# Will this change to a Trainium2 kernel pass its check?

The kernel runs 3 model parts in a row (retnet, hunyuan, clip) on the 8 cores of one Trainium2 chip. It is written with Tile and Bass and kept as a source tree under src/, which a build step joins into one file. The check builds it, runs it in the instruction-level simulator with the race detector on, and compares the outputs with a reference. The source before the change passes.

## The change

~~~diff
--- a/src/common/memory.py
+++ b/src/common/memory.py
@@ -137,7 +137,7 @@
 hunyuan.bup    7
 hunyuan.up     0 1 2 3 4 5
 hunyuan.x2     6 7
-hunyuan.warm   6 7 2 6
+hunyuan.warm   6 7 6 6 7 2
 
 clip.mm        0 1 2
 clip.s         3 4
--- a/src/hunyuan/config.py
+++ b/src/hunyuan/config.py
@@ -26,9 +26,9 @@
 S00 S01 S02 warm3 R0 S10 S11 S12 E00 R1 M200 E01 M210 M201 E02 M211 M202 E10 M212 E11 V00 R2 M300 E12 V01 M310 M301
 E20 M311 V02 M302 E21 M312 V10 V11 R3 E22 V12 X0 E30 V20 E31 V21 E32 V22 V30 V31 V32 X1
 """
-ORDER_OUTPUT = "text kv0 kn0 kv1 kn1 vecs gateo base mix0 warm3 mix1 gain share open o0 o4 o8"
+ORDER_OUTPUT = "text kv0 kn0 kv1 kn1 vecs gateo base warm2 mix0 warm5 mix1 gain share open o0 o4 o8"
 ORDER_CROSS = """
-cq0 bco cq1 cn0 cs0 cq2 cn1 cs1 cq3 cn2 ct0 late cs2 cv0 cn3 ct1 cs3 cv1 ct2 modx land tx0 cv2 ct3
+cq0 bco cq1 cn0 cs0 cq2 cn1 cs1 cq3 cn2 ct0 late cs2 cv0 cn3 ct1 cs3 cv1 ct2 modx land warm2 tx0 cv2 ct3
 modf co0 cv3 tx5 co5 tx8 warm1 co8
 """
 PARTS = {0: 5, 5: 8, 8: KT}
--- a/src/hunyuan/layer.py
+++ b/src/hunyuan/layer.py
@@ -19,7 +19,7 @@
     plan_wqkv, square,
 )
 from src.hunyuan.mod import (
-    mod_finish, mod_matvec, silu_cond, spread_qkv_bias, turn_early_vectors, turn_head_vectors, turn_vectors,
+    Matvec, mod_finish, mod_matvec, silu_cond, spread_qkv_bias, turn_early_vectors, turn_head_vectors, turn_vectors,
 )
 from src.hunyuan.output import o_group, residual_base, share_own_rows, turn_mix
 from src.hunyuan.plan import (
@@ -57,6 +57,14 @@
     part = L.keep("part_" + name, [P, every.shape[2]])
     mod_matvec(L, pieces, cols, part[:])
     block.share(every[:], part[:], name)
+def modulate_first(L, n):
+    if n == 0:
+        L.first_mod = Matvec(L, L.wm01, [slice(t, D, KT) for t in range(KT)])
+    L.first_mod.part(n)
+    if n + 1 == L.first_mod.parts:
+        part = L.keep("part_mod01", [P, L.m01.shape[2]])
+        L.first_mod.total(part[:])
+        L.before.block.share(L.m01[:], part[:], "mod01")
 def finish_first(L, _):
     L.mod01 = L.keep("mod01", [P, 22])
     mod_finish(L, L.m01[:], L.mod01[:], L.b01[:])
@@ -79,7 +87,7 @@
     "w": first_weights, "small": small_loads, "wo": second_weights, "sq": first_square, "store": store_early, "begin": begin, "heads": lambda L, _: head_tiles(L), "tables": begin_norm, "cond": lambda L, _: silu_cond(L),
     "early": lambda L, _: turn_early_vectors(L), "bias": lambda L, _: spread_qkv_bias(L),
     "gains": lambda L, _: turn_head_vectors(L),
-    "mod": lambda L, _: modulate(L, L.wm01, [slice(t, D, KT) for t in range(KT)], L.before.block, L.m01, "mod01"),
+    "mod": modulate_first,
     "finish": finish_first, "mo": ln_moments, "rs": ln_rstd, "apply": ln_apply,
     "turn": turn_tiles, "qkv": qkv_matmul, "norm": qkv_norm, "own": share_own_rows, "index": read_index,
     "modo": lambda L: modulate(L, L.wm2, COLS[0:KT], L.heads_block, L.m2, "mod2"), "qk": qk_turn, "max": early_max,
--- a/src/hunyuan/mod.py
+++ b/src/hunyuan/mod.py
@@ -20,14 +20,26 @@
 def two_parts(L, out, v):
     L.nc.vector.tensor_copy(out[:, :, 0], v)
     L.nc.vector.tensor_tensor(out[:, :, 1], v, out[:, :, 0], ALU.subtract)
+class Matvec:
+    def __init__(self, L, pieces, cols):
+        self.L, self.pieces, self.cols = L, pieces, cols
+        self.ps = L.bank("mod", [P, len(pieces) * len(cols), 2])
+    @property
+    def parts(self):
+        return 2 * len(self.pieces)
+    def part(self, n):
+        (k, i), cols = divmod(n, len(self.pieces)), self.cols
+        height = (128, 48)[k]
+        products(self.L, [(self.ps[:, i * len(cols) + j, :], self.pieces[i][k][:, c], self.L.sil[0:height, k, :], n + j == 0, k == 1)
+                          for j, c in enumerate(cols)])
+    def total(self, out):
+        self.L.nc.vector.tensor_reduce(out, self.ps[:], AXX, ALU.add)
 @scoped
-def mod_matvec(L, pieces, cols, part):
-    n = len(cols)
-    ps = L.bank("mod", [P, len(pieces) * n, 2])
-    for k, height in ((0, 128), (1, 48)):
-        products(L, [(ps[:, i * n + j, :], w[k][:, c], L.sil[0:height, k, :], i + j + k == 0, k == 1)
-                     for i, w in enumerate(pieces) for j, c in enumerate(cols)])
-    L.nc.vector.tensor_reduce(part, ps[:], AXX, ALU.add)
+def mod_matvec(L, pieces, cols, out):
+    matvec = Matvec(L, pieces, cols)
+    for n in range(matvec.parts):
+        matvec.part(n)
+    matvec.total(out)
 def mod_finish(L, every, dst, bias):
     L.nc.vector.tensor_reduce(dst, every.rearrange("p r t -> p t r"), AXX, ALU.add)
     L.nc.vector.tensor_tensor(dst, dst, bias, ALU.add)
--- a/src/schedule.py
+++ b/src/schedule.py
@@ -5,8 +5,8 @@
 from src.hunyuan.plan import modulation_tiles
 from src.retnet import layer as retnet
 BETWEEN = """
-r:x3 h:w0 h:begin0 h:small0 h:sq0 r:D0 r:X5 r:x2 r:x4 r:x5 r:n2 r:U2 h:index h:cond0 r:D1 r:F0 r:t2 r:n3 h:mod0 r:U3 h:wo0 r:D2 r:F1 r:t3 r:n4
-h:mo0 r:U4 h:store0 h:heads0 h:early0 h:bias0 r:D3 h:gains0 r:F2 r:t4 r:n5 h:mo1 r:U5
+r:x3 h:w0 h:begin0 h:small0 h:sq0 r:D0 r:X5 r:x2 r:x4 r:x5 r:n2 r:U2 h:index h:cond0 r:D1 h:mod0 r:F0 r:t2 r:n3 r:U3
+h:mod1 h:wo0 r:D2 h:mod2 r:F1 r:t3 r:n4 h:mod3 h:mo0 r:U4 h:store0 h:heads0 h:early0 h:bias0 r:D3 h:gains0 r:F2 r:t4 r:n5 h:mo1 r:U5
 """
 LAST = """
 h:store1 h:tables0 h:rs0 h:rs1 r:D4 h:apply0 h:apply1 r:t5 h:finish0 r:D5 r:F3 h:turn0 r:F4 h:mo2 h:rs2
~~~

## Review

The diff alters the hunyuan.warm line in src/common/memory.py, splits mod_matvec into a Matvec class, and issues its parts between other steps. The first question, from that hunk, is what the numbers on the hunyuan.warm line mean and which other names hold banks 6, 7 and 2.

~~~text
$ cat -n src/common/memory.py | sed -n '85,164p'
85	176992  7040   clip.heads            clip.start        clip.layers
86	184032  3200   clip.x                clip.start        clip.layers
87	187232  6400   clip.hid              clip.start        clip.layers
88	193888  5120   clip.koth             hunyuan.down      clip.layers
89	199520  7680   clip.y                clip.start        clip.layers
90	207200  4480   clip.norm2            clip.start        clip.layers
91	"""
92	BANKS = """
93	retnet.v       0 7 6 0 0 0
94	retnet.g       5 4 3 2 2 6
95	retnet.qk      2 1 2 6 1 3
96	retnet.pre     0 5
97	retnet.st      2 7 1 7 5 7 2 4
98	retnet.mix     0 4 5 3 4 1
99	retnet.mixT    5 3 4 6 6 0
100	retnet.o       1 7 5 7 6 7
101	retnet.x1      5 3 2 3 2 7
102	retnet.u       4 5
103	retnet.hidT    1 6 6 6 6 6
104	retnet.d       0 1 2 3
105	retnet.sum     7
106	
107	hunyuan.cond   7
108	hunyuan.mod    7 7 3
109	hunyuan.bqkv   6
110	hunyuan.heads  7
111	hunyuan.vec    6
112	hunyuan.turn   0 1 2
113	hunyuan.qk     3 4
114	hunyuan.v      5 6
115	hunyuan.turnqk 7
116	hunyuan.max    0 1 2 3 4 5 0 1 2 0 1 5
117	hunyuan.half   0 1
118	hunyuan.exp    2 4
119	hunyuan.row    7
120	hunyuan.pv     6
121	hunyuan.text   0 1
122	hunyuan.kv     4 5
123	hunyuan.textk  6
124	hunyuan.xown   1 2
125	hunyuan.mix    3
126	hunyuan.o      0 1 2
127	hunyuan.cq     0 1
128	hunyuan.cqn    2
129	hunyuan.cs     3 4 7 3 0 1 4 7
130	hunyuan.cturn  5
131	hunyuan.cpv    6
132	hunyuan.mix2   2
133	hunyuan.co     0 1 7
134	hunyuan.mean   3
135	hunyuan.var    4
136	hunyuan.gate   5
137	hunyuan.bup    7
138	hunyuan.up     0 1 2 3 4 5
139	hunyuan.x2     6 7
140	hunyuan.warm   6 7 2 6
141	
142	clip.mm        0 1 2
143	clip.s         3 4
144	clip.t         6 7 5
145	"""
146	AREAS = {name: (int(lo), int(size), STAGES.index(a), STAGES.index(b))
147	         for lo, size, name, a, b in (line.split() for line in PLAN.splitlines() if line)}
148	TURNS = {kind: [int(b) for b in banks] for kind, *banks in (line.split() for line in BANKS.splitlines() if line)}
149	def check():
150	    for name, (lo, size, a, b) in AREAS.items():
151	        assert 0 <= lo and lo + size <= END and lo % 32 == 0 and a <= b, name
152	        for other, (lo2, size2, a2, b2) in AREAS.items():
153	            apart = lo + size <= lo2 or lo2 + size2 <= lo or b < a2 or b2 < a
154	            assert other == name or apart, (name, other)
155	    assert all(0 <= b < 8 for banks in TURNS.values() for b in banks)
~~~

The lines did not show which rule picks an entry of a line, but TURNS at line 148 of src/common/memory.py turns each line into a bank list, and hunyuan.warm, hunyuan.mod (7 7 3), hunyuan.mix2 (2) and hunyuan.x2 (6 7) are among the lines that hold the banks in question. From TURNS and L.bank: where is a bank taken, and by whom?

~~~text
$ grep -rnE 'TURNS|def bank|\.bank\(|def scoped|@scoped|warm' src
src/retnet/start.py:3:from src.common.products import keep_warm, product, turn
src/retnet/start.py:13:    v, g = ([L.bank(kind, [P, DV]) for _ in FIRST] for kind in "vg")
src/retnet/start.py:14:    qk = [L.bank("qk", [P, 4, P]) for _ in range(2)]
src/retnet/start.py:110:        warm = lambda n: keep_warm(L, self.g[0], L.ones, n)
src/retnet/start.py:111:        warm(WARM[0])
src/retnet/start.py:113:        warm(WARM[1])
src/retnet/start.py:121:                warm(int(i))
src/retnet/start.py:139:        ps = L.bank("pre", [P, NB, P], BF)
src/retnet/project.py:10:            L.qk_ps[b] = L.bank("qk", [P, 4, P])
src/retnet/ffn.py:18:    ps = L.bank("x1", [P, NJ, P], BF)
src/retnet/ffn.py:39:    turn_strided(L, L.bank("hidT", [P, NE, P], BF), L.hid[b], NE, L.hidT[b])
src/retnet/retention.py:7:    L.st_ps[b] = [L.bank("st", [P, 4, P]) for _ in range(b // 4 + 1)]
src/retnet/retention.py:40:    turn_strided(L, L.bank("mixT", [P, NE, P], BF), L.mixg[b], NE, L.mixT[b])
src/hunyuan/cross.py:8:@scoped
src/hunyuan/cross.py:10:    acc = L.bank("cq", [P, 4, OWN])
src/hunyuan/cross.py:24:@scoped
src/hunyuan/cross.py:26:    ss = L.bank("cqn", [OWN, 4])
src/hunyuan/cross.py:30:@scoped
src/hunyuan/cross.py:34:        s = L.bank("cs", [OWN, 2, M_TXT])
src/hunyuan/cross.py:45:@scoped
src/hunyuan/cross.py:47:    tp = L.bank("cturn", [P, 8, OWN], BF)
src/hunyuan/cross.py:51:@scoped
src/hunyuan/cross.py:53:    pv, pt = L.bank("cpv", [OWN, 4, E + 1]), L.turned[g]
src/hunyuan/cross.py:58:@scoped
src/hunyuan/cross.py:60:    tp, m1 = L.bank("mix2", [P, 8, OWN], BF), PARTS[m0]
src/hunyuan/cross.py:63:@scoped
src/hunyuan/cross.py:67:        L.co_ps = [L.bank("co", [P, 4, OWN]) for _ in range(3)]
src/hunyuan/cross.py:75:@scoped
src/hunyuan/cross.py:77:    mean = L.bank("mean", [P, OWN])
src/hunyuan/cross.py:84:@scoped
src/hunyuan/cross.py:86:    var = L.bank("var", [P, OWN])
src/hunyuan/config.py:26:S00 S01 S02 warm3 R0 S10 S11 S12 E00 R1 M200 E01 M210 M201 E02 M211 M202 E10 M212 E11 V00 R2 M300 E12 V01 M310 M301
src/hunyuan/config.py:29:ORDER_OUTPUT = "text kv0 kn0 kv1 kn1 vecs gateo base mix0 warm3 mix1 gain share open o0 o4 o8"
src/hunyuan/config.py:32:modf co0 cv3 tx5 co5 tx8 warm1 co8
src/hunyuan/output.py:9:@scoped
src/hunyuan/output.py:14:        tp = L.bank("xown", [P, 8, OWN], BF)
src/hunyuan/output.py:17:@scoped
src/hunyuan/output.py:19:    tp = L.bank("mix", [P, KT, HALF], BF)
src/hunyuan/output.py:23:@scoped
src/hunyuan/output.py:26:    acc = L.bank("o", [P, 4, OWN])
(122 lines in all)
~~~

The forty lines listed L.bank calls in retnet, cross.py and output.py, but were cut before src/common, layer.py and mod.py, so the release rule is not shown. From TURNS and L.bank, in src/common: where is the bank drawn?

~~~text
$ grep -rnE 'TURNS|def bank|def scoped|def keep_warm|def products|\.bank\(|turns|\.release|free' src/common
src/common/products.py:8:    ps = L.bank(kind, shape)
src/common/products.py:11:def products(m, sums):
src/common/products.py:25:def keep_warm(m, ps, const, n):
src/common/arena.py:1:from src.common.memory import AREAS, END, TURNS, check
src/common/arena.py:14:        self.serial, self.turns = 0, dict.fromkeys(TURNS, 0)
src/common/arena.py:21:    def bank(self, kind, shape, dtype):
src/common/arena.py:23:        turn, self.turns[kind] = self.turns[kind], self.turns[kind] + 1
src/common/arena.py:24:        bank, name = TURNS[kind][turn % len(TURNS[kind])], kind.replace(".", "_")
src/common/arena.py:60:    def bank(self, kind, shape, dtype=F32):
src/common/arena.py:61:        return self.arena.bank(f"{self.layer}.{kind}", shape, dtype)
src/common/order.py:16:def scoped(fn):
src/common/vectors.py:15:        ps = self.L.bank(kind, [128, -(-self.n // 32) * 32], BF)
src/common/memory.py:148:TURNS = {kind: [int(b) for b in banks] for kind, *banks in (line.split() for line in BANKS.splitlines() if line)}
src/common/memory.py:155:    assert all(0 <= b < 8 for banks in TURNS.values() for b in banks)
src/common/planner.py:4:        self, *ops, join=False, bank=None, banks=1, hold=None, keep=False, free=False, room=None, needs=(), sets=None,
src/common/planner.py:7:        self.ops, self.engine, self.join, self.keep, self.free = ops, ops[0][0], join, keep, free
src/common/planner.py:146:        for cell in cells + (self.holding[place].pop(0) if cost.free else []):
~~~

The listing of all of src stopped at src/hunyuan/output.py:26, so the warm callers of hunyuan's layer.py and plan.py are not yet shown. From warm2, warm5 and ORDER_CROSS in the diff: how does layer.py dispatch a warm step?

~~~text
$ grep -rnE 'keep_warm|"warm|ORDER_|BETWEEN|mod_matvec|wm01|\.sil\b|m01\b|def bank' src
src/retnet/config.py:28:ORDER_START = """
src/retnet/config.py:34:ORDER_EMPTY = "V0 G0 V1 G1 V2 G2"
src/retnet/config.py:35:ORDER_ATTN = """
src/retnet/config.py:42:ORDER_LAST_MIX = "pv5 ln5 o2 gate5 r2 T5"
src/retnet/config.py:43:ORDER_FFN = "O3 n0 X2 U0 X3 O4 t0 n1 U1 X4 O5 t1"
src/retnet/layer.py:5:from src.retnet.config import CW, EARLY, NB, NJ, ORDER_ATTN, ORDER_EMPTY, ORDER_FFN, ORDER_LAST_MIX
src/retnet/layer.py:37:    run(L, ORDER_EMPTY, STEPS)
src/retnet/layer.py:43:    run(L, ORDER_ATTN, STEPS)
src/retnet/layer.py:45:    run(L, ORDER_LAST_MIX, STEPS)
src/retnet/layer.py:55:    run(L, ORDER_FFN, STEPS)
src/retnet/start.py:3:from src.common.products import keep_warm, product, turn
src/retnet/start.py:8:    CW, DV, FIRST, GR, GRANULES, LATER, LATER_W, NB, NJ, ORDER_START, WARM, XPARTS,
src/retnet/start.py:110:        warm = lambda n: keep_warm(L, self.g[0], L.ones, n)
src/retnet/start.py:114:        for word in ORDER_START.split():
src/hunyuan/config.py:21:ORDER_QKV = """
src/hunyuan/config.py:25:ORDER_HEADS = """
src/hunyuan/config.py:29:ORDER_OUTPUT = "text kv0 kn0 kv1 kn1 vecs gateo base mix0 warm3 mix1 gain share open o0 o4 o8"
src/hunyuan/config.py:30:ORDER_CROSS = """
src/hunyuan/layer.py:9:from src.hunyuan.config import D, HT, KT, NT, ORDER_CROSS, ORDER_HEADS, ORDER_OUTPUT, ORDER_QKV, OWN, SL
src/hunyuan/layer.py:22:    mod_finish, mod_matvec, silu_cond, spread_qkv_bias, turn_early_vectors, turn_head_vectors, turn_vectors,
src/hunyuan/layer.py:52:    L.wm01, plan_m01 = plan_wmod(L, "w_mod01", 0, 22 * 128, pieces=2)
src/hunyuan/layer.py:53:    L.stream.load(plan_m01)
src/hunyuan/layer.py:58:    mod_matvec(L, pieces, cols, part[:])
src/hunyuan/layer.py:62:    mod_finish(L, L.m01[:], L.mod01[:], L.b01[:])
src/hunyuan/layer.py:82:    "mod": lambda L, _: modulate(L, L.wm01, [slice(t, D, KT) for t in range(KT)], L.before.block, L.m01, "mod01"),
src/hunyuan/layer.py:87:    "warm": lambda L, n: L.warm(n), "text": text_turn,
src/hunyuan/layer.py:107:    run(L, ORDER_QKV, STEPS)
src/hunyuan/layer.py:109:    run(L, ORDER_HEADS, STEPS)
src/hunyuan/layer.py:117:    run(L, ORDER_OUTPUT, STEPS)
src/hunyuan/layer.py:121:    run(L, ORDER_CROSS, STEPS)
src/hunyuan/plan.py:4:from src.common.products import keep_warm
src/hunyuan/plan.py:16:        keep_warm(self, self.bank("warm", [P, 512]), self.ones, n)
src/hunyuan/plan.py:18:    L.m01, L.m2, L.m345 = (L.keep(f"mall{n}", [P, 8, n]) for n in (22, 11, 33))
src/hunyuan/mod.py:12:    L.sil = L.keep("sil", [P, 2, 2], BF)
src/hunyuan/mod.py:19:    two_parts(L, L.sil, t[:])
src/hunyuan/mod.py:24:def mod_matvec(L, pieces, cols, part):
src/hunyuan/mod.py:28:        products(L, [(ps[:, i * n + j, :], w[k][:, c], L.sil[0:height, k, :], i + j + k == 0, k == 1)
src/hunyuan/mod.py:37:    L.nc.vector.tensor_copy(L.b01[:, 0:KT], L.bm01[:, 0, :])
src/hunyuan/mod.py:38:    L.nc.vector.tensor_scalar(L.b01[:, KT:22], L.bm01[:, 1, :], 1.0, None, ALU.add)
src/hunyuan/loads.py:46:    L.bm01 = L.take("bias_rows", "bm01", [P, 2, KT], BF)
(47 lines in all)
~~~

The grep on src/common showed that arena.py:23-24 draws a kind's banks in turn, one entry per call, and the last grep that plan.py:16 draws warm. What happens in arena.py when a second tile is drawn on an occupied bank?

~~~text
$ cat -n src/common/arena.py | sed -n '1,75p'
1	from src.common.memory import AREAS, END, TURNS, check
2	from src.common.names import BF, F32, U16
3	BANK = 2048
4	def width(shape, dtype):
5	    size = 2 if dtype in (BF, U16) else 4
6	    for n in shape[1:]:
7	        size *= n
8	    return -(-size // 32) * 32
9	class Arena:
10	    def __init__(self, tc, stack):
11	        check()
12	        self.sbuf = stack.enter_context(tc.sbuf_pool(name="arena", bufs=1))
13	        self.psum = stack.enter_context(tc.psum_pool(name="banks", bufs=1))
14	        self.serial, self.turns = 0, dict.fromkeys(TURNS, 0)
15	    def area(self, name):
16	        return Area(self, name, *AREAS[name][:2])
17	    def place(self, name, shape, dtype, offset):
18	        self.serial += 1
19	        assert offset + width(shape, dtype) <= END, name
20	        return self.sbuf.tile(shape, dtype, name=f"{name}_{self.serial}", offset=offset)
21	    def bank(self, kind, shape, dtype):
22	        self.serial += 1
23	        turn, self.turns[kind] = self.turns[kind], self.turns[kind] + 1
24	        bank, name = TURNS[kind][turn % len(TURNS[kind])], kind.replace(".", "_")
25	        return self.psum.tile(shape, dtype, name=f"{name}_{self.serial}", offset=BANK * bank)
26	class Area:
27	    def __init__(self, arena, name, start, size):
28	        self.arena, self.name, self.start, self.size = arena, name, start, size
29	        self.taken = 0
30	    def at(self, name, shape, dtype, offset=0):
31	        assert offset + width(shape, dtype) <= self.size, (self.name, name, offset, self.size)
32	        return self.arena.place(name, shape, dtype, self.start + offset)
33	    def take(self, name, shape, dtype):
34	        offset, self.taken = self.taken, self.taken + width(shape, dtype)
35	        return self.at(name, shape, dtype, offset)
36	    def ring(self, name, shape, dtype, n):
37	        offset, size = self.taken, width(shape, dtype)
38	        self.taken += n * size
39	        return Ring(self, name, [offset + k * size for k in range(n)], shape, dtype)
40	class Ring:
41	    def __init__(self, area, name, places, shape, dtype):
42	        self.area, self.name, self.places, self.shape, self.dtype, self.turn = area, name, places, shape, dtype, 0
43	    def next(self, shape=None):
44	        place, self.turn = self.places[self.turn % len(self.places)], self.turn + 1
45	        return self.area.at(self.name, shape or self.shape, self.dtype, place)
46	class Tenant:
47	    def __init__(self, arena, layer):
48	        self.arena, self.layer, self.areas = arena, layer, {}
49	    def area(self, name):
50	        full = name if name in AREAS else f"{self.layer}.{name}"
51	        if full not in self.areas:
52	            self.areas[full] = self.arena.area(full)
53	        return self.areas[full]
54	    def take(self, area, name, shape, dtype=F32):
55	        return self.area(area).take(name, shape, dtype)
56	    def at(self, area, name, shape, dtype=F32, offset=0):
57	        return self.area(area).at(name, shape, dtype, offset)
58	    def ring(self, area, name, shape, dtype, n):
59	        return self.area(area).ring(name, shape, dtype, n)
60	    def bank(self, kind, shape, dtype=F32):
61	        return self.arena.bank(f"{self.layer}.{kind}", shape, dtype)
~~~

The grep on src/common gave order.py:16 as the definition of scoped. From the @scoped line that the diff keeps on mod_matvec and omits from Matvec: what does scoped free at the end of a function?

~~~text
$ cat -n src/common/order.py | sed -n '1,50p'
1	from src.common.names import DATA
2	def run(L, order, steps):
3	    for word in order.split():
4	        name = word.rstrip("0123456789")
5	        steps[name](L, *map(int, word[len(name):]))
6	def weave(order, layers):
7	    for word in order.split():
8	        name, step = word.split(":")
9	        L, steps = layers[name]
10	        run(L, step, steps)
11	def chain(*steps):
12	    def all_of_them(L, *digits):
13	        for step in steps:
14	            step(L, *digits)
15	    return all_of_them
16	def scoped(fn):
17	    def step(L, *args, **kw):
18	        tag = fn.__name__ + "_".join(str(a) for a in args if isinstance(a, (int, str)))
19	        with L.nc.named_scope(tag):
20	            return fn(L, *args, **kw)
21	    return step
22	def after(m, later, earlier, reason="loads go between the exchanges"):
23	    m.tc.add_manual_dep(later.ins, earlier.ins.name, DATA, reason=reason)
24	def beside(m, later, earlier, reason="other quadrants of the PSUM bank"):
25	    m.tc.declare_no_dep(later.ins, earlier.ins, reason=reason)
26	def seen_by(engine, tiles):
27	    return engine.keepalive_nop([engine.lower_ap(t[:]) for t in tiles])
~~~

The grep located ORDER_QKV, ORDER_HEADS, ORDER_OUTPUT and ORDER_CROSS in src/hunyuan/config.py. From the diff's warm2 and warm5 hunks: in what order do the warm steps fall, how many are there, and which bank users stand around each?

~~~text
$ cat -n src/hunyuan/config.py | sed -n '1,40p'
1	from src.common.names import ALL_AXES, P
2	T, D, H, E = 768, 1408, 16, 88
3	KT = D // P
4	NT = T // P
5	M_TXT, D_TXT = 256, 1024
6	HID = 6144 // 8
7	HT = HID // P
8	SL = D // 8
9	OWN = T // 8
10	HALF = OWN // 2
11	SCALE = 0.106600358
12	EPS = 1e-6
13	def input_shard_spec():
14	    cols, rows, vec = (None, ALL_AXES), (ALL_AXES, None), (ALL_AXES,)
15	    return {
16	        "cond": cols, "w_mod": rows,
17	        "w_q": cols, "w_k": cols, "w_v": cols, "b_q": vec, "b_k": vec, "b_v": vec,
18	        "w_ck": cols, "w_cv": cols, "b_ck": vec, "b_cv": vec,
19	        "w_up": cols, "b_up": vec, "w_down": rows,
20	    }
21	ORDER_QKV = """
22	qk0 apply2 apply3 norm1 turn2 mo4 rs4 qkv2 apply4 qk1 mo5 rs5 norm2 qkv3 apply5 turn4 qk2 norm3
23	qkv4 norm4 own qkv5 qk3 norm5 max1 qk4 qk5 modo
24	"""
25	ORDER_HEADS = """
26	S00 S01 S02 warm3 R0 S10 S11 S12 E00 R1 M200 E01 M210 M201 E02 M211 M202 E10 M212 E11 V00 R2 M300 E12 V01 M310 M301
27	E20 M311 V02 M302 E21 M312 V10 V11 R3 E22 V12 X0 E30 V20 E31 V21 E32 V22 V30 V31 V32 X1
28	"""
29	ORDER_OUTPUT = "text kv0 kn0 kv1 kn1 vecs gateo base mix0 warm3 mix1 gain share open o0 o4 o8"
30	ORDER_CROSS = """
31	cq0 bco cq1 cn0 cs0 cq2 cn1 cs1 cq3 cn2 ct0 late cs2 cv0 cn3 ct1 cs3 cv1 ct2 modx land tx0 cv2 ct3
32	modf co0 cv3 tx5 co5 tx8 warm1 co8
33	"""
34	PARTS = {0: 5, 5: 8, 8: KT}
~~~

The grep located the start-of-layer steps in src/hunyuan/layer.py, among them the modulate lambda that the diff replaces. From those lines: which part does modulate write?

~~~text
$ cat -n src/hunyuan/layer.py | sed -n '36,115p'
36	    L.stream.load(plan_cond(L) + bias_rows(L) + head_rows(L))
37	def qkv_weights(L):
38	    L.stream.load(plan_wqkv(L))
39	def first_square(L, _):
40	    L.wo = square(L, {"w_o_first": EARLY, "w_o_mid": 1, "w_o_late": 3})
41	    L.stream.load(plan_o(L, slice(0, EARLY), cut=4), depth=3)
42	def store_early(L, tt):
43	    L.stream.hold([L.before.landed[tt + 1]])
44	    L.before.store(tt)
45	def second_weights(L, _):
46	    L.wm2, plan_m2 = plan_wmod(L, "w_mod2", 22 * 128, 11 * 128)
47	    L.stream.load(plan_m2)
48	def begin_norm(L, _):
49	    qkv_tiles(L)
50	    L.nc.scalar.preload_act_table_set("natural_log_exp_and_others")
51	def first_weights(L, _):
52	    L.wm01, plan_m01 = plan_wmod(L, "w_mod01", 0, 22 * 128, pieces=2)
53	    L.stream.load(plan_m01)
54	def read_index(L):
55	    L.m.index(L.nc.vector)
56	def modulate(L, pieces, cols, block, every, name):
57	    part = L.keep("part_" + name, [P, every.shape[2]])
58	    mod_matvec(L, pieces, cols, part[:])
59	    block.share(every[:], part[:], name)
60	def finish_first(L, _):
61	    L.mod01 = L.keep("mod01", [P, 22])
62	    mod_finish(L, L.m01[:], L.mod01[:], L.b01[:])
63	def finish_mod(L, every, a, b):
64	    mod_finish(L, every, L.modT[:, a * KT:b * KT], L.vec["b_mod"][:, a * KT:b * KT])
65	def output_bias(L):
66	    L.nc.vector.tensor_tensor(L.x1T[:], L.x1T[:], spread(L.vec["b_co"], OWN), ALU.add)
67	def loads_go_on(L):
68	    L.heads_block.all_sent("sent_keys", 1, [L.kc])
69	    L.stream.open_gate(L.gate, L.kc, L.nc.gpsimd)
70	    L.heads_block.all_sent("sent_values", 1, [L.vc])
71	def ffn_modulation(L):
72	    finish_mod(L, L.m345[:], 1, 4)
73	    split_gate(L)
74	    split_shift(L)
75	def land(L):
76	    own_tiles(L)
77	    L.cross_block = open_block(L, [*L.cAll, L.rall, L.x2tok], "first0 first1 second rstd x2tok")
78	STEPS = {
79	    "w": first_weights, "small": small_loads, "wo": second_weights, "sq": first_square, "store": store_early, "begin": begin, "heads": lambda L, _: head_tiles(L), "tables": begin_norm, "cond": lambda L, _: silu_cond(L),
80	    "early": lambda L, _: turn_early_vectors(L), "bias": lambda L, _: spread_qkv_bias(L),
81	    "gains": lambda L, _: turn_head_vectors(L),
82	    "mod": lambda L, _: modulate(L, L.wm01, [slice(t, D, KT) for t in range(KT)], L.before.block, L.m01, "mod01"),
83	    "finish": finish_first, "mo": ln_moments, "rs": ln_rstd, "apply": ln_apply,
84	    "turn": turn_tiles, "qkv": qkv_matmul, "norm": qkv_norm, "own": share_own_rows, "index": read_index,
85	    "modo": lambda L: modulate(L, L.wm2, COLS[0:KT], L.heads_block, L.m2, "mod2"), "qk": qk_turn, "max": early_max,
86	    "E": exp_scores, "V": weigh_values, "M": maxima, "S": last_max, "R": max_row, "X": send_mix,
87	    "warm": lambda L, n: L.warm(n), "text": text_turn,
88	    "kv": text_kv, "kn": text_norm, "vecs": turn_vectors, "gateo": lambda L: finish_mod(L, L.m2[:], 0, 1),
89	    "base": residual_base, "mix": turn_mix, "gain": text_gain, "share": text_share,
90	    "open": loads_go_on, "o": o_group,
91	    "cq": cq_group, "bco": output_bias, "cn": cq_norm, "cs": cross_scores, "ct": cross_turn, "late": lambda L: L.stream.later("w_up", plan_up(L), L.Vall),
92	    "cv": cross_values, "tx": turn_mix2, "co": co_part,
93	    "modx": lambda L: modulate(L, L.wm345, COLS[0:KT], L.heads_block, L.m345, "mod345"), "land": land, "modf": ffn_modulation,
94	}
95	def take_rows(L, handover, y):
96	    L.y, L.before = y, handover
97	def project(L):
98	    attention_tiles(L)
99	    exchanged_tiles(L)
100	    L.heads_block = open_block(
101	        L, [L.m2, L.m345, L.xown, L.Kall, L.Vall, *L.mixg], "mod2 mod345 xown keys values mix0 mix1 sent_keys sent_values")
102	    L.stream.hold([L.before.landed[NT - 1]])
103	    for tt in range(2, NT):
104	        L.before.store(tt)
105	    L.stream.prefetch("text", [plan_text(L), plan_late_vectors(L)])
106	    text_tiles(L)
107	    run(L, ORDER_QKV, STEPS)
108	def attention(L):
109	    run(L, ORDER_HEADS, STEPS)
110	    L.gate = L.stream.gate("keys_sent")
111	    L.wcq, L.wco = square(L, {"w_cq": 4, "w_cq_late": 2}), square(L, {"w_co": 6})
112	    plan_cq, plan_co = plan_square(L, L.wcq, "w_cq", cut=2), plan_square(L, L.wco, "w_co")
113	    L.wm345, plan_m345 = plan_wmod(L, "w_mod345", 33 * 128, 33 * 128, pieces=3)
114	    L.stream.prefetch("cross", [plan_o(L, slice(EARLY, None)), plan_cq, plan_co[:3], L.gate, plan_m345, plan_co[3:]])
115	def output(L):
~~~

Config lines 26, 29 and 32 gave HEADS warm3, OUTPUT warm3, CROSS warm1; scoped is a label and releases nothing. Hazards: warm entries landing on a live bank (co holds 0, 1, 7 around CROSS warm1), and mod on bank 7 from mod0 to mod3 under retnet steps. Who else draws warm, and where is co_ps drawn?

~~~text
$ grep -rnE '\.warm\b|def warm|keep_warm\(|co_ps|def co_part|def turn_mix2|m0 ==|if m1|def x2|"(co|bup|x2|up|cond)"' src/hunyuan
src/hunyuan/cross.py:59:def turn_mix2(L, m0):
src/hunyuan/cross.py:64:def co_part(L, k0):
src/hunyuan/cross.py:67:        L.co_ps = [L.bank("co", [P, 4, OWN]) for _ in range(3)]
src/hunyuan/cross.py:69:        n, acc = min(4, KT - g), L.co_ps[g // 4]
src/hunyuan/config.py:16:        "cond": cols, "w_mod": rows,
src/hunyuan/layer.py:79:    "w": first_weights, "small": small_loads, "wo": second_weights, "sq": first_square, "store": store_early, "begin": begin, "heads": lambda L, _: head_tiles(L), "tables": begin_norm, "cond": lambda L, _: silu_cond(L),
src/hunyuan/layer.py:87:    "warm": lambda L, n: L.warm(n), "text": text_turn,
src/hunyuan/layer.py:92:    "cv": cross_values, "tx": turn_mix2, "co": co_part,
src/hunyuan/layer.py:137:    L.warm(1)
src/hunyuan/plan.py:15:    def warm(self, n):
src/hunyuan/plan.py:16:        keep_warm(self, self.bank("warm", [P, 512]), self.ones, n)
src/hunyuan/plan.py:77:    L.part, L.u3 = ring("part", "part", [P, D], BF, 3), ring("up", "u3", [P, 8, HALF], F32, 3)
src/hunyuan/mod.py:8:    c = L.bank("cond", [P, 2])
src/hunyuan/ffn.py:14:    bps, L.bup = L.bank("bup", [P, HT, 2]), L.keep("bup", [P, HT])
src/hunyuan/ffn.py:44:        tp = L.bank("x2", [P, 8, 128], BF)
src/hunyuan/ffn.py:57:    ups = [L.bank("up", [P, 8, HALF]) for _ in range(HT)]
src/hunyuan/ffn.py:66:    _up_finish(L, summed(L, "up", [P, 8, HALF], [_up_term(L, 1, ht, kt) for kt in range(KT)]), 1, ht)
src/hunyuan/loads.py:7:    L.cond = L.keep("cond", [1, SL], BF)
src/hunyuan/loads.py:8:    return [Load(L.cond[:], L.ins["cond"][:, :], tile=L.cond)]
~~~

Warm is drawn by the warm steps and by layer.py:137. With arena.py:23-24, the changed list gives HEADS 6, OUTPUT 7 and 6, CROSS warm2 6 and warm1 7; co_ps comes from cross.py:67. Is the third co tile, on bank 7, still being written or read after CROSS warm1, in co8?

~~~text
$ cat -n src/hunyuan/cross.py | sed -n '28,92p'
28	        product(L, ss[:, i:i + 1], [(L.squared[g][:, i, :], L.ones[0:E, 0:1])])
29	    rsqrt_act(L, L.rq[:, 4 * g:4 * g + 4], ss[:], 1.0 / E, L.eps[0:OWN])
30	@scoped
31	def cross_scores(L, g):
32	    neg, sc = L.cneg.next(), []
33	    for i in range(0, 4, 2):
34	        s = L.bank("cs", [OWN, 2, M_TXT])
35	        for k in range(2):
36	            h = 4 * g + i + k
37	            product(L, s[:, k, :], [(L.qc[0:E, h, :], L.Kall[0:E, h // 2, h % 2, :])])
38	        negated_max(L, neg[:, i:i + 2], s[:])
39	        sc.append(s)
40	    L.nc.vector.tensor_tensor(neg[:], neg[:], L.rq[:, 4 * g:4 * g + 4], ALU.mult)
41	    p = L.weights[g] = L.p.next()
42	    for i in range(4):
43	        h = 4 * g + i
44	        exponents(L, p[:, i, :], sc[i // 2][:, i % 2, :], bias=neg[:, i:i + 1], scale=L.rq[:, h:h + 1])
45	@scoped
46	def cross_turn(L, g):
47	    tp = L.bank("cturn", [P, 8, OWN], BF)
48	    turn(L, [(tp[:, 2 * i + k, :], L.weights[g][:, i, 128 * k:128 * k + 128]) for i in range(4) for k in range(2)])
49	    L.turned[g] = L.cpt.next()
50	    L.nc.vector.tensor_copy(L.turned[g][:], tp[:])
51	@scoped
52	def cross_values(L, g):
53	    pv, pt = L.bank("cpv", [OWN, 4, E + 1]), L.turned[g]
54	    for i in range(4):
55	        h = 4 * g + i
56	        product(L, pv[:, i, :], [(pt[:, 2 * i + k, :], L.Vall[:, h // 2, k, h % 2, :]) for k in range(2)])
57	    weighted_means(L, L.mix2[:, 4 * g:4 * g + 4, :], pv, L.crec.next()[:], E)
58	@scoped
59	def turn_mix2(L, m0):
60	    tp, m1 = L.bank("mix2", [P, 8, OWN], BF), PARTS[m0]
61	    turn_blocks(L, tp, rows(L.mix2[:]), range(m0, m1))
62	    L.nc.vector.tensor_copy(L.mix2T[:, m0:m1, :], tp[:, 0:m1 - m0, :])
63	@scoped
64	def co_part(L, k0):
65	    k1 = PARTS[k0]
66	    if k0 == 0:
67	        L.co_ps = [L.bank("co", [P, 4, OWN]) for _ in range(3)]
68	    for g in range(0, KT, 4):
69	        n, acc = min(4, KT - g), L.co_ps[g // 4]
70	        products(L, [(acc[:, mm, :], L.wco.row(kt)[:, 128 * (g + mm):128 * (g + mm) + 128], L.mix2T[:, kt, :],
71	                      mm == 0 and kt == 0, kt == KT - 1) for mm in range(n) for kt in range(k0, k1)])
72	        if k1 == KT:
73	            L.nc.vector.tensor_tensor(L.x2T[:, g:g + n, :], acc[:, 0:n, :], L.x1T[:, g:g + n, :], ALU.add)
74	            L.nc.scalar.copy(L.x2b[:, g:g + n, :], L.x2T[:, g:g + n, :])
75	@scoped
76	def centre(L):
77	    mean = L.bank("mean", [P, OWN])
78	    feature_sum(L, mean[:], L.ones, [L.x2b[:, m, :] for m in range(KT)])
79	    for hf in range(2):
80	        ts = slice(HALF * hf, HALF * hf + HALF)
81	        centred(L, L.cT[:, hf, :, :], mean[:, ts].unsqueeze(1).to_broadcast([P, KT, HALF]), L.x2T[:, :, ts], D)
82	def squares(L):
83	    L.nc.vector.tensor_tensor(L.csq[:], L.cT[:], L.cT[:], ALU.mult)
84	@scoped
85	def deviation(L):
86	    var = L.bank("var", [P, OWN])
87	    feature_sum(L, var[:], L.ones, [L.csq[:, :, m, :] for m in range(KT)])
88	    rsqrt_act(L, L.rstd[:], var[:], 1.0 / D, L.eps[:])
~~~

Yes: cross.py:67-73 keeps co_ps[2] on bank 7 through co0, co5 and co8, and ORDER_CROSS puts warm1, now on bank 7, between tx8 and co8. What does Tile do when a tile is placed by offset over an older tile that is still used later: a wait cycle, a refusal, or a lost owner?

~~~text
$ grep -rnE 'offset=.*(overlap|release|wait|tile)|overlap.*(tile|release|offset|live|older|slot)|(tile|release|older|slot).*overlap|released tile|after (it|its|the) .*releas|use.after.(free|release)|deadlock.*(tile|slot|release|cycle)' docs
(library or docs, not printed)
~~~

The grep pointed to lines 48 to 61 of docs/trainium-docs/programming-models/02-tile.md: Tile adds a wait before the first write of a tile placed over an earlier one. From psum.tile with offset in arena.py:25: do those lines say what comes of a placement whose older tile, here co_ps[2], is used again later?

~~~text
$ cat -n docs/trainium-docs/programming-models/02-tile.md | sed -n '44,80p'
(library or docs, not printed)
~~~

The lines answered in part: for a tile placed with offset=, Tile holds the first write back behind the last use of those tiles that were written before it on the same bytes. For CROSS warm1 that last use is in co8, behind it in ORDER_CROSS. Still open: mod on bank 7 under the retnet steps, and whether the scheduler may move co8 ahead. Does the build stop?

## Verdict

1. The change splits mod01 into mod0 to mod3, adds warm steps in ORDER_OUTPUT and ORDER_CROSS, and replaces hunyuan.warm 6 7 2 6 by 6 7 6 6 7 2. arena.py:23-24 gives one entry per draw, in program order.
2. Before: HEADS warm3 took 6, OUTPUT warm3 7, CROSS warm1 2, layer.py:137 6. Now: HEADS 6, OUTPUT warm2 7, OUTPUT warm5 6, CROSS warm2 6, CROSS warm1 7, layer.py:137 2.
3. cross.py:67 draws three co tiles in co0, on banks 0, 1 and 7. cross.py:70-73 adds to all three in co0, co5 and co8, and reads them in co8. ORDER_CROSS has co5 tx8 warm1 co8. The former bank 2 was clear of them; mix2, also on 2, is copied out at cross.py:62 before warm1.
4. Now the warm1 tile lies on bank 7 over the live co_ps[2]. Per the Tile page, its first write waits for the last use of co_ps[2], which is in co8, later in the order. The warm products and the co8 products likely share one engine, so if the scheduler keeps their written order, each waits on the other. This risk weighs most: deadlock.
5. CROSS warm2 on bank 6 meets cpv tiles, which are read inside their step (cross.py:53-57), so no cycle appears there.
6. Open: mod on bank 7 stays live from mod0 to mod3 under retnet steps whose draws were not traced. If another bank 7 tile falls there, the outcome is likely again a deadlock. Also open: whether the scheduler may reorder co8 before warm1.

Forecast: deadlock.

## The check

~~~text
tile_stack_retnet_hunyuan_clip_b.py: 50 modules, 3137 lines
E   concourse.bass_interp.DeadlockException: Deadlock detected!
E   Tile hunyuan_warm_681_4155 (needed by I-4156, InstMatmult from src/common/products.py:27) is waiting for a slot of tag 'offset=14336 bytes=2048 bufs=1 align_bytes=32' of pool 'banks' (bufs=1); all of that tag's slots are held by hunyuan_co_676_4040.
E   If the tiles on a line above must be live at the same time, raise bufs= for their tag or give some of them another tag.
E   If tiles on the same bytes must be live at the same time, give one of them other bytes, for example with offset= or a larger ring window.
Core 0 deadlocked waiting for tile slot hunyuan_warm_681_4155 (space=PSUM, bytes=262144, tag=Some("offset=14336 bytes=2048 bufs=1 align_bytes=32_banks_98")) in I-4156
(cores stuck: [0]; every core's waits and its program are in check.log)
1 failed
~~~

## Finding the cause

The build stopped as forecast: hunyuan_warm_681 wants offset 14336, which is 7 times 2048, held by hunyuan_co_676. The last warm draw, at layer.py:137, moved from bank 6 to 2 in the change. From that draw: what surrounds it, so that its bank can be chosen?

~~~text
$ cat -n src/hunyuan/layer.py | sed -n '122,170p'
122	    L.stream.prefetch("cross", [plan_o(L, slice(EARLY, None)), plan_cq, plan_co[:3], L.gate, plan_m345, plan_co[3:]])
123	def output(L):
124	    residual_tiles(L)
125	    run(L, ORDER_OUTPUT, STEPS)
126	def cross(L):
127	    L.x2T = L.xpT
128	    cross_tiles(L)
129	    run(L, ORDER_CROSS, STEPS)
130	def second_norm(L):
131	    block = L.cross_block
132	    centre(L)
133	    for i, (k0, k1) in enumerate(((0, 3), (3, KT))):
134	        block.share(L.cAll[0][:, :, k0:k1, :], L.cT[:, 0, k0:k1, :], f"first{i}")
135	    squares(L)
136	    prepare_up(L)
137	    own_gate(L)
138	    deviation(L)
139	    block.share(L.rall[:], L.rstd[:], "rstd")
140	    block.share(L.cAll[1][:], L.cT[:, 1, :, :], "second")
141	    L.stream.later("w_down", plan_down(L), L.rall)
142	    L.nc.scalar.preload_act_table(ACTF.Gelu_apprx_tanh)
143	    ffn_tiles(L)
144	    L.m.index(L.nc.tensor)
145	    L.warm(1)
146	def up(L):
147	    up_first(L, lambda: residual_rows(L))
148	    L.recv = [L.take("recv", "recv", [P, 8, SL], BF) for _ in range(NT)]
149	    for ht in range(HT):
150	        up_second(L, ht)
151	    L.handover = Handover(L, "handover.second", NT, SL)
152	    L.down_block = L.handover.open([f"{n}{tt}" for n in ("recv", "rows") for tt in range(NT)], also=L.recv)
153	def down(L, host):
154	    for tt in range(NT):
155	        part = L.part.next()
156	        for i, cols in enumerate(DOWN_COLS):
157	            last = {"sets": ("recv", tt), "lag": 4.5 + tt} if i == len(DOWN_COLS) - 1 else {}
158	            yield Cost(("pe", 0.0029 * (cols.stop - cols.start)), bank="mm", rank=1)
159	            d = down_matmul(L, host, tt, cols)
160	            host.plan.later(Cost(("act", 0.6), rank=1, **last), partial(down_empty, L, tt, d, part, cols))
161	def finish(L, host):
162	    for tt in range(NT):
163	        yield Cost(("pe", 0.75), bank="t", needs=[("recv", tt)], rank=0)
164	        total = down_sum(L, host, tt)
165	        host.plan.later(Cost(("dve", 0.8), sets=("landed", tt), lag=5.0, rank=0), partial(down_finish, L, tt, total))
166	    yield Cost(("pool", 0.0), join=True)
167	    L.stream.hold(L.recv)
168	    yield Cost(("pool", 0.1), needs=[("v", 0, "a")])
169	    L.handover.all_sent()
~~~

The lines showed that the draw at layer.py:145 follows the second norm and precedes up; they did not show which bank suits it best. Bank 6 is its entry from before the change, as bank 2 is for CROSS warm1. Does the kernel pass once both late draws are back on those banks?

The message names hunyuan_warm_681, waiting for offset 14336 (2048 times bank 7), held by hunyuan_co_676. co_part in src/hunyuan/cross.py draws banks 0, 1 and 7 in co0 and still adds to all three tiles in co8. ORDER_CROSS puts warm1 between tx8 and co8. The change adds one warm draw in ORDER_OUTPUT and one in ORDER_CROSS, so this warm1 is the fifth draw, and the new line "hunyuan.warm 6 7 6 6 7 2" in src/common/memory.py gives it bank 7; before, as third draw of 6 7 2 6, it had bank 2. The warm product waits for the last use of the co tile, which lies in co8, issued after it. The products of co8 likely wait in turn behind the warm product on its engine, which closes the cycle.

~~~diff
--- a/src/common/memory.py
+++ b/src/common/memory.py
@@ -137,7 +137,7 @@
 hunyuan.bup    7
 hunyuan.up     0 1 2 3 4 5
 hunyuan.x2     6 7
-hunyuan.warm   6 7 6 6 7 2
+hunyuan.warm   6 7 6 6 2 6
 
 clip.mm        0 1 2
 clip.s         3 4
~~~

The build should get past the warm product in ORDER_CROSS, since bank 2 was last used there by mix2, which is copied out before warm1. The last warm draw is back on bank 6. The kernel likely passes; any remaining risk lies in the split mod steps on bank 7, which did not stop the build before this point.

~~~text
tile_stack_retnet_hunyuan_clip_b.py: 50 modules, 3137 lines
Relative error of output 0 in the simulator: 4.580e-03
Relative error of output 1 in the simulator: 5.369e-03
Relative error of output 2 in the simulator: 6.714e-03
1 passed
~~~

## Why

In src/common/memory.py the changed hunyuan.warm line reads 6 7 6 6 7 2, and src/common/arena.py takes one entry per draw. With one more warm step in ORDER_OUTPUT and one in ORDER_CROSS, warm1 of ORDER_CROSS became the fifth draw and got bank 7. The third co tile of src/hunyuan/cross.py lies there from co0 through co8, and warm1 stands before co8. The build deadlocked: hunyuan_warm_681 waited for offset 14336, held by hunyuan_co_676. With 6 7 6 6 2 6 the check passed. That patch changed the last two entries together, so the runs do not isolate the fifth, though the message names the co tile. The warm tile drawn between tx8 and co8 deadlocked on bank 7, still in use by a co tile, and passed on bank 2, before the change and after the patch.

Read before the verdict: src/common/memory.py:85-164, src/common/arena.py:1-75, src/common/order.py:1-50, src/hunyuan/config.py:1-40, src/hunyuan/layer.py:36-115, src/hunyuan/cross.py:28-92, docs/trainium-docs/programming-models/02-tile.md:44-80.
